# Will this change to a Trainium2 kernel pass its check?

The kernel runs 3 model parts in a row (nomic, lumina, bloom560) on the 8 cores of one Trainium2 chip. It is written with Tile and Bass and kept as a source tree under src/, which a build step joins into one file. The check builds it, runs it in the instruction-level simulator with the race detector on, and compares the outputs with a reference. The source before the change passes.

## The change

~~~diff
--- a/src/lumina/ffn.py
+++ b/src/lumina/ffn.py
@@ -56,7 +56,7 @@
         next(side, None)
     k.t[f"l_hid_free{q % 2}"] = done
     k.section.finish(k.pool, [k.at(f"l_part{q % 2}")], act.now)
-def rows(k, q):
+def rows(k, q, banks=(3, 3)):
     nc, pe, act, dve = k.nc, k.pe, k.act, k.dve
     t0, n = PARTS[q]
     parts, s = k.at(f"l_sum{q}"), k.at("l_s")[:, :, 0 : KB * n]
@@ -70,9 +70,9 @@
     ready = residual(k, q, slice(0, KB), s[:, 0, :], done)[1]
     for half in range(2):
         yield
-        done = turn(k, q, half, 3, ready)
+        done, bank = turn(k, q, half, banks[half], ready), banks[half]
         lane, copy = (act, nc.scalar.copy) if half else (dve, nc.vector.tensor_copy)
-        k.free[3] = lane.do([done], copy, k.at(f"l_rows{q}")[:, 768 * half : 768 * half + 768], k.bank(3, BF)[0:n, 0:768])
+        k.free[bank] = lane.do([done], copy, k.at(f"l_rows{q}")[:, 768 * half : 768 * half + 768], k.bank(bank, BF)[0:n, 0:768])
 def last_rows(k, q):
     nc, pe, act, dve = k.nc, k.pe, k.act, k.dve
     n = PARTS[q][1]
--- a/src/lumina/plan.py
+++ b/src/lumina/plan.py
@@ -15,8 +15,9 @@
     front = pack(
         at, ("l_c6", (128, 6, OWN), F32), ("l_sq6", (128, 6, OWN), BF), ("l_zA", (128, 3, OWN), BF), ("l_zB", (128, 3, OWN), BF),
         *((f"l_{n}{i}", s, t) for i in range(2) for n, s, t in (
-            ("raw", (128, 6, 64), BF), ("ra", (128, 6, 64), BF), ("rb", (128, 6, 64), BF), ("rot", (128, 6, 64), BF),
+            ("raw", (128, 6, 64), BF), ("ra", (128, 6, 64), BF), ("rb", (128, 6, 64), BF),
             ("sqh", (128, 6, 64), BF), ("ss", (128, 6), F32), ("lnh", (128, 6), F32), ("rs", (128, 6), F32))),
+        *((f"l_rot{i}", (128, 6, 64), BF) for i in range(3)),
     )
     attn = pack(at, ("l_pT0", (128, KT, 512), BF), ("l_pT1", (128, KT, 512), BF))
     tail = pack(
--- a/src/lumina/qkv.py
+++ b/src/lumina/qkv.py
@@ -4,6 +4,7 @@
 from src.common.warm import warm
 from src.lumina.config import EPS, HEADS, KT
 EARLY = 3
+LAG = 3
 def products(k, t, half):
     nc, pe, w = k.nc, k.pe, k.at("l_w")
     b0, z = (0, 2, 6)[t % 3], k.at(f"l_zs{'AB'[half]}")
@@ -38,32 +39,33 @@
     scale = act.do([done, k.t.get(f"l_rs_free{i}")], nc.scalar.activation, rs[:], ln[:], EXP, scale=-0.5)
     raw, a, b = (k.at(f"l_{name}{i}")[:].rearrange("p (h n) e -> p h n e", n=2) for name in ("raw", "ra", "rb"))
     cos, sin = (k.at("l_tabs")[:, n, :, t, :].unsqueeze(1).to_broadcast([128, 3, 2, 64]) for n in range(2))
-    done = rotate(k, raw, a, b, a, cos, sin, k.t[f"l_raw{t}"], k.t.get(f"l_rs_free{i}"))
+    dve.wait(k.t.get(f"l_rs_free{i}"))
+    done = rotate(k, raw, a, b, a, cos, sin, k.t[f"l_raw{t}"], None)
     k.t[f"l_raw_free{i}"] = done
-    a, rot = k.at(f"l_ra{i}"), k.at(f"l_rot{i}")
+    a, rot = k.at(f"l_ra{i}"), k.at(f"l_rot{t % LAG}")
     k.t[f"l_rot{t}"] = k.t[f"l_rs_free{i}"] = pool.do(
-        [done, scale, k.t.get(f"l_rot_free{i}"), pool.now], nc.gpsimd.tensor_tensor, rot[:], a[:], rs[:].unsqueeze(2).to_broadcast([128, 6, 64]), MUL)
+        [done, scale, k.t.get(f"l_rot_free{t % LAG}"), pool.now], nc.gpsimd.tensor_tensor, rot[:], a[:], rs[:].unsqueeze(2).to_broadcast([128, 6, 64]), MUL)
 def transpose_heads(k, t):
-    i = t % 2
-    k.t[f"l_rot_free{i}"], k.t["heads"][t] = heads.transpose(k, k.at(f"l_rot{i}"), True, t, 4 + i, k.t[f"l_rot{t}"])
+    i = t % LAG
+    k.t[f"l_rot_free{i}"], k.t["heads"][t] = heads.transpose(k, k.at(f"l_rot{i}"), True, t, 4 + t % 2, k.t[f"l_rot{t}"])
 def run(k, arrived, attention):
     k.t["heads"] = {}
     k.pe.wait(k.t["l_w"], k.t["l_bias"], k.t["l_ones"])
     for t in range(EARLY):
         products(k, t, 0)
-    for t in range(KT + 2):
+    for t in range(KT + LAG):
         if t < KT:
             project_tile(k, t)
             if t == 0:
                 arrived()
-        if t == KT:
+        if t == KT + 1:
             warm(k, 6, 2)
-        if t == KT + 1:
+        if t == KT + 2:
             attention.start(0, 1)
             attention.start(1, 2)
             warm(k, 6, 3)
-        if t > 1:
-            transpose_heads(k, t - 2)
+        if t >= LAG:
+            transpose_heads(k, t - LAG)
         if t < KT:
             rotate_tile(k, t)
 
--- a/src/schedule.py
+++ b/src/schedule.py
@@ -113,11 +113,13 @@
     ffn_part(k, 3, bloom, after(6, l_ffn.rows(k, 2)))
     ex.send("sum3", l_ffn.part(k, 3))
     send_y1(k, ex, 2)
-    ffn_part(k, 4, bloom, drain=bloom, sent="b_part")
+    rows = after(3, l_ffn.rows(k, 3, (3, 4)))
+    ffn_part(k, 4, both(bloom, rows), drain=bloom, sent="b_part")
     ex.send("sum4", l_ffn.part(k, 4))
     ex.send("b_parts", k.at("b_part")[:])
     with section(k, "lumina_rows3", k.act):
-        l_ffn.last_rows(k, 3)
+        for _ in rows:
+            pass
     send_y1(k, ex, 3)
     with section(k, "lumina_rows4"):
         warm(k, 6, 4)
~~~

## Review

The change touches src/lumina/ffn.py, src/lumina/plan.py, src/lumina/qkv.py and src/schedule.py. Which files make up the source tree below src?

~~~text
$ wc -l src/*
    1 src/NAME
   86 src/bloom/attend.py
   22 src/bloom/cache.py
   18 src/bloom/config.py
   54 src/bloom/ffn.py
   15 src/bloom/final.py
   15 src/bloom/first.py
   20 src/bloom/norm.py
   24 src/bloom/plan.py
   19 src/bloom/setup.py
  206 src/build.py
   33 src/common/arena.py
  104 src/common/attn.py
   34 src/common/consts.py
   29 src/common/core.py
   50 src/common/exchange.py
   25 src/common/heads.py
   27 src/common/lanes.py
   15 src/common/linear.py
    6 src/common/names.py
   58 src/common/norm.py
   53 src/common/plan.py
   15 src/common/rotary.py
   24 src/common/section.py
   81 src/common/stream.py
   38 src/common/swiglu.py
    6 src/common/warm.py
    8 src/lumina/attend.py
   21 src/lumina/config.py
  107 src/lumina/ffn.py
   44 src/lumina/fold.py
   21 src/lumina/inputs.py
   25 src/lumina/mod.py
   67 src/lumina/oproj.py
   50 src/lumina/plan.py
   68 src/lumina/qkv.py
   19 src/lumina/z.py
    8 src/main.py
   20 src/nomic/attend.py
   14 src/nomic/config.py
   41 src/nomic/ffn.py
   35 src/nomic/inputs.py
   35 src/nomic/oproj.py
   15 src/nomic/output.py
   24 src/nomic/plan.py
   81 src/nomic/qkv.py
  177 src/schedule.py
 1958 total
~~~

The listing gave 47 files, with src/lumina/ffn.py at 107 lines and src/schedule.py at 177. What does the function rows in src/lumina/ffn.py wait for, and which bank does it name?

~~~text
$ cat -n src/lumina/ffn.py | sed -n '1,80p'
1	from src.bloom import first
2	from src.common.names import ADD, BF, MUL, TANH
3	from src.lumina.config import FB, KB, PARTS
4	from src.lumina.mod import mod
5	def take(k):
6	    k.t["l_ffn"] = {name: [k.stream.take(f"l_{name}") for _ in range(3)] for name in ("gate", "up", "down")}
7	def weights(k, name, b, f):
8	    units = k.t["l_ffn"][name]
9	    return units[f // 4][:, b, f % 4 * 128 : f % 4 * 128 + 128] if name == "down" else units[b // 4][:, b % 4, f * 128 : f * 128 + 128]
10	def part(k, q):
11	    size = 8 * KB * PARTS[q][1]
12	    return k.at(f"l_part{q % 2}")[:, 0:size].rearrange("p (r c) -> p r c", r=8)
13	def hidden(k, q, side):
14	    nc, pe, act, dve = k.nc, k.pe, k.act, k.dve
15	    x, hid = k.at(f"l_h2_{q}")[:].rearrange("p r (b j) -> p b r j", b=KB), k.at(f"l_hid{q % 2}")
16	    act_free, w = k.t.get(f"l_hid_free{q % 2}"), 8 * PARTS[q][1]
17	    for f in range(FB):
18	        i = f % 2
19	        banks, done = (4 + i, 6 + i), []
20	        tanh, silu = k.at(f"l_tanh{i}")[:, 0:w], k.at(f"l_silu{i}")[:, 0:w]
21	        for bank, name in zip(banks, ("gate", "up")):
22	            ps = k.bank(bank)[:, 0:w]
23	            pe.wait(k.free[bank])
24	            for b in range(KB):
25	                inst = nc.tensor.matmul(ps, weights(k, name, b, f), x[:, b], start=b == 0, stop=b == KB - 1)
26	            done.append(pe.tick(inst))
27	            if bank == banks[0]:
28	                t = act.do([done[0], k.t.get(f"l_tanh{i}")], nc.scalar.activation, tanh, ps, TANH, scale=0.5)
29	                s = k.free[bank] = k.t[f"l_tanh{i}"] = dve.do([t], nc.vector.scalar_tensor_tensor, silu, tanh, 1.0, ps, ADD, MUL)
30	            if f < FB - 1 and (w > 128 or bank == banks[1]):
31	                next(side, None)
32	        if (q, f) == (len(PARTS) - 1, FB - 1):
33	            for unit in k.t["l_ffn"]["gate"] + k.t["l_ffn"]["up"]:
34	                k.stream.release(unit, done[1])
35	        k.free[banks[1]] = k.t["l_hid"] = dve.do([s, done[1], act_free], nc.vector.scalar_tensor_tensor, hid[:, f, 0:w], silu, 0.5, ps, MUL, MUL)
36	    next(side, None)
37	def down(k, q, side):
38	    nc, pe, act = k.nc, k.pe, k.act
39	    n = PARTS[q][1]
40	    w, hid = 8 * n, k.at(f"l_hid{q % 2}")
41	    per, out = 512 // w, part(k, q).rearrange("p r (o j) -> p o r j", o=KB)
42	    pe.wait(k.t["l_hid"])
43	    for o in range(0, KB, per):
44	        left = (KB - o) // per - 1
45	        bank = 7 - left % 4
46	        pe.wait(k.free[bank])
47	        for i in range(per):
48	            for b in range(FB):
49	                inst = nc.tensor.matmul(k.bank(bank)[:, w * i : w * i + w], weights(k, "down", b, o + i), hid[:, b, 0:w], start=b == 0, stop=b == FB - 1)
50	        done = pe.tick(inst)
51	        src = k.bank(bank)[:, 0 : w * per].rearrange("p (o r j) -> p o r j", o=per, r=8)
52	        taken = first.part(k, o, per, src, done) if q == 0 and o < 8 else None
53	        k.free[bank] = act.do([done, taken], nc.scalar.copy, out[:, o : o + per], src)
54	        if left == 2:
55	            k.section.finish(act, [k.arena.psum[2]], act.now)
56	        next(side, None)
57	    k.t[f"l_hid_free{q % 2}"] = done
58	    k.section.finish(k.pool, [k.at(f"l_part{q % 2}")], act.now)
59	def rows(k, q):
60	    nc, pe, act, dve = k.nc, k.pe, k.act, k.dve
61	    t0, n = PARTS[q]
62	    parts, s = k.at(f"l_sum{q}"), k.at("l_s")[:, :, 0 : KB * n]
63	    for i in range(4):
64	        dve.do([], nc.vector.tensor_tensor, s[:, i, :], parts[:, i, :], parts[:, i + 4, :], ADD)
65	        if i % 2:
66	            yield
67	    for i, m in ((0, 2), (1, 3), (0, 1)):
68	        done = dve.do([dve.now], nc.vector.tensor_tensor, s[:, i, :], s[:, i, :], s[:, m, :], ADD)
69	    yield
70	    ready = residual(k, q, slice(0, KB), s[:, 0, :], done)[1]
71	    for half in range(2):
72	        yield
73	        done = turn(k, q, half, 3, ready)
74	        lane, copy = (act, nc.scalar.copy) if half else (dve, nc.vector.tensor_copy)
75	        k.free[3] = lane.do([done], copy, k.at(f"l_rows{q}")[:, 768 * half : 768 * half + 768], k.bank(3, BF)[0:n, 0:768])
76	def last_rows(k, q):
77	    nc, pe, act, dve = k.nc, k.pe, k.act, k.dve
78	    n = PARTS[q][1]
79	    parts, w, sums, ready = k.at(f"l_sum{q}"), KB // 2 * n, [], []
80	    for half in range(2):
~~~

The earlier listing gave src/lumina/plan.py 50 lines. How does the plan place front, attn and tail, and which other packs share their bytes?

~~~text
$ cat -n src/lumina/plan.py | sed -n '1,50p'
1	from src.common.arena import pack
2	from src.common.names import BF, F32
3	from src.common.stream import matrix
4	from src.lumina.config import D, KB, KT, MOST, OWN, PARTS
5	def persist(at):
6	    return pack(
7	        at, ("l_cond", (128, 2, 12), F32), ("l_c12", (128, 12), BF), ("l_own", (128, 9), F32), ("l_mod", (128, 8, 9), F32), ("l_scale", (128, 2, 12), F32),
8	        ("l_shift", (128, 12), BF), ("l_xT", (128, 6, OWN), BF), ("l_ln", (128, OWN), F32), ("l_r", (128, OWN), F32),
9	    )
10	def folded(at):
11	    return pack(at, ("l_w", (128, 6, 576), BF), ("l_wt", (128, 576), F32), ("l_bias", (128, 576), BF), ("l_ones", (128, 128), BF))
12	def tables(at):
13	    return pack(at, ("l_cos", (128, KT, 32), BF), ("l_sin", (128, KT, 32), BF), ("l_gain", (128, 2, 64), BF), ("l_tabs", (128, 2, 2, KT, 64), BF))
14	def work(heads, at):
15	    front = pack(
16	        at, ("l_c6", (128, 6, OWN), F32), ("l_sq6", (128, 6, OWN), BF), ("l_zA", (128, 3, OWN), BF), ("l_zB", (128, 3, OWN), BF),
17	        *((f"l_{n}{i}", s, t) for i in range(2) for n, s, t in (
18	            ("raw", (128, 6, 64), BF), ("ra", (128, 6, 64), BF), ("rb", (128, 6, 64), BF), ("rot", (128, 6, 64), BF),
19	            ("sqh", (128, 6, 64), BF), ("ss", (128, 6), F32), ("lnh", (128, 6), F32), ("rs", (128, 6), F32))),
20	    )
21	    attn = pack(at, ("l_pT0", (128, KT, 512), BF), ("l_pT1", (128, KT, 512), BF))
22	    tail = pack(
23	        heads, ("l_res", (128, KB, OWN), F32), *((f"l_h{q}", (128, KB, n), BF) for q, (_, n) in enumerate(PARTS)), ("l_c", (128, KB, OWN), F32),
24	        *((f"l_{n}{i}", (128, 256), F32) for i in range(2) for n in ("tanh", "silu")), *((f"l_hid{i}", (128, 4, 256), BF) for i in range(2)),
25	    )
26	    over = {**pack(tail["l_tanh0"].at, ("l_mT", (128, KB, OWN), BF), ("l_sq", (128, KB, OWN), BF)), **pack(tail["l_h0"].at, ("l_xb", (128, KB, OWN), BF))}
27	    assert tail["l_hid1"].end <= attn["l_pT1"].end and tail["l_res"].end <= at
28	    last = pack(tail["l_c"].at, *((f"l_{n}{i}", (128, KB, MOST), t) for n, t in (("y", F32), ("yT", BF)) for i in range(2)))
29	    sums = pack(tail["l_hid1"].end, ("l_s", (128, 4, KB * MOST), F32))
30	    return {**front, **attn, **tail, **over, **last, **sums}
31	def sums(at):
32	    return pack(at, *((f"l_part{i}", (128, 8 * KB * MOST), BF) for i in range(2)))
33	def loads_mod(ins):
34	    w = ins["lumina_w_mod"]
35	    return [("l_wmod", (128, 4, 384), [(0, w[u * 512 : u * 512 + 512, c * 384 : c * 384 + 384])]) for c in range(3) for u in range(3)]
36	def loads(ins):
37	    qkv = []
38	    for u in range(4):
39	        rows = slice(u * 384, u * 384 + 384)
40	        qkv.append(("l_qkv", (128, 3, 576), [(192 * i, ins[f"lumina_w_{n}"][rows, :]) for i, n in enumerate("kqv")]))
41	    ffn = [unit for n in ("gate", "up", "down") for unit in matrix(f"l_{n}", ins[f"lumina_w_{n}"], 4, 512)]
42	    return qkv, loads_o(ins["lumina_w_o"]), ffn
43	def loads_o(w):
44	    out = []
45	    for c in range(0, D, 512):
46	        for u in range(2):
47	            out.append(("l_o", (128, 4, 512), [((0, 0), w[768 * u : 768 * u + 768, c : c + 512].rearrange("(k q) c -> q k c", q=192)[0:128])]))
48	        pairs = w[:, c : c + 512].rearrange("(m two q) c -> two q m c", two=2, q=192)
49	        out.append(("l_o", (128, 4, 512), [((64 * two, 0), pairs[two, 128:192]) for two in range(2)]))
50	    return out
~~~

Before the change rows puts both halves through bank 3; front grows by one rot buffer, and front and attn share their start address. The hazards are the last part's PSUM, the wait lists, the rot rotation and the memory above front. What do last_rows, residual and turn do?

~~~text
$ cat -n src/lumina/ffn.py | sed -n '76,107p'
76	def last_rows(k, q):
77	    nc, pe, act, dve = k.nc, k.pe, k.act, k.dve
78	    n = PARTS[q][1]
79	    parts, w, sums, ready = k.at(f"l_sum{q}"), KB // 2 * n, [], []
80	    for half in range(2):
81	        total = k.bank(4 + half)[:, 0:w]
82	        pe.wait(k.free[4 + half])
83	        for r in range(8):
84	            inst = nc.tensor.matmul(total, k.ident, parts[:, r, w * half : w * half + w], start=r == 0, stop=r == 7)
85	        sums.append((total, pe.tick(inst)))
86	    for half, (total, done) in enumerate(sums):
87	        k.free[4 + half], done = residual(k, q, slice(6 * half, 6 * half + 6), total, done)
88	        ready.append(done)
89	    for half in range(2):
90	        done = turn(k, q, half, 6 + half, ready[half])
91	        lane, copy = (dve, nc.vector.tensor_copy) if half else (act, nc.scalar.copy)
92	        k.free[6 + half] = lane.do([done], copy, k.at(f"l_rows{q}")[:, 768 * half : 768 * half + 768], k.bank(6 + half, BF)[0:n, 0:768])
93	def residual(k, q, blocks, total, done):
94	    dve, nc, (t0, n), nb = k.dve, k.nc, PARTS[q], blocks.stop - blocks.start
95	    y, yT = (k.at(f"l_{name}{q % 2}")[:, blocks, 0:n] for name in ("y", "yT"))
96	    gate = mod(k, 5)[:, blocks].unsqueeze(2).to_broadcast([128, nb, n])
97	    read = dve.do([done, k.t.get(f"l_y{q % 2}")], nc.vector.tensor_tensor, y, total.rearrange("p (b j) -> p b j", b=nb), gate, MUL)
98	    k.t[f"l_y{q % 2}"] = dve.do([read, k.t.get(f"l_yT{q % 2}")], nc.vector.tensor_tensor, yT, y, k.at("l_res")[:, blocks, t0 : t0 + n], ADD)
99	    return read, k.t[f"l_y{q % 2}"]
100	def turn(k, q, half, bank, ready):
101	    n = PARTS[q][1]
102	    yT, ps = k.at(f"l_yT{q % 2}")[:, :, 0:n], k.bank(bank, BF)[0:n, 0:768]
103	    k.pe.wait(ready, k.free[bank])
104	    for i in range(6):
105	        inst = k.nc.tensor.transpose(ps[:, 128 * i : 128 * i + 128], yT[:, 6 * half + i, :], k.ident)
106	    k.t[f"l_yT{q % 2}"] = done = k.pe.tick(inst)
107	    return done
~~~

The earlier print of src/lumina/ffn.py gave down a choice of banks 7 minus left mod 4. What stands before and after lines 113 to 125 of src/schedule.py in the parts of the Lumina feed-forward stage?

~~~text
$ cat -n src/schedule.py | sed -n '81,160p'
81	def after(n, side):
82	    for _ in range(n):
83	        yield
84	    yield from side
85	def once(n, call):
86	    for _ in range(n):
87	        yield
88	    call()
89	def both(*sides):
90	    while [side for side in sides if next(side, side) is not side]:
91	        yield
92	def lumina_ffn_and_bloom(k, ex):
93	    with section(k, "lumina_ffn0", k.act):
94	        l_ffn.take(k)
95	        l_ffn.hidden(k, 0, once(1, lambda: k.stream.go(None, k.pe.now)))
96	        l_ffn.down(k, 0, iter(()))
97	        k.section.finish(k.pool, [k.at("b_part0")], k.dve.now)
98	    ex.send("b_part0", k.at("b_part0")[:].rearrange("p b t -> p (b t)"))
99	    ex.send("sum0", l_ffn.part(k, 0))
100	    send_h(k, ex, 2)
101	    bloom = after(5, b_attend.steps(k, lambda scored: k.stream.open(BEHIND_SCORES, scored)))
102	    ffn_part(k, 1, bloom, after(7, l_ffn.rows(k, 0)))
103	    ex.send("sum1", l_ffn.part(k, 1))
104	    send_h(k, ex, 3)
105	    send_h(k, ex, 4)
106	    ex.next_group()
107	    ffn_part(k, 2, bloom, after(6, l_ffn.rows(k, 1)), behind=lambda: k.stream.open(BEHIND_H2, k.pe.now), drain=bloom, sent="b_mix")
108	    ex.send("b_mix", k.at("b_mix")[:])
109	    ex.send("sum2", l_ffn.part(k, 2))
110	    send_y1(k, ex, 0)
111	    send_y1(k, ex, 1)
112	    bloom = after(5, b_ffn.steps(k))
113	    ffn_part(k, 3, bloom, after(6, l_ffn.rows(k, 2)))
114	    ex.send("sum3", l_ffn.part(k, 3))
115	    send_y1(k, ex, 2)
116	    ffn_part(k, 4, bloom, drain=bloom, sent="b_part")
117	    ex.send("sum4", l_ffn.part(k, 4))
118	    ex.send("b_parts", k.at("b_part")[:])
119	    with section(k, "lumina_rows3", k.act):
120	        l_ffn.last_rows(k, 3)
121	    send_y1(k, ex, 3)
122	    with section(k, "lumina_rows4"):
123	        warm(k, 6, 4)
124	        l_ffn.last_rows(k, 4)
125	    send_y1(k, ex, 4)
126	    with section(k, "bloom_final"):
127	        final.run(k)
128	    k.nc.scalar.dma_start(k.outs[2][:, :], k.at("b_y2")[:])
129	def ffn_part(k, q, bloom, rows=iter(()), behind=None, drain=iter(()), sent=None):
130	    with section(k, f"lumina_ffn{q}", k.act):
131	        side = both(bloom, rows)
132	        l_ffn.hidden(k, q, side)
133	        if behind:
134	            behind()
135	        l_ffn.down(k, q, side)
136	        for _ in both(rows, drain):
137	            pass
138	        if sent:
139	            k.section.finish(k.pool, [k.at(sent)], k.dve.now)
140	def pieces(q):
141	    t0, n = PARTS[q]
142	    for h in range(2):
143	        a, b = max(t0, 64 * h), min(t0 + n, 64 * h + 64)
144	        if a < b:
145	            yield h, a - 64 * h, slice(a - t0, b - t0)
146	def send_y1(k, ex, q):
147	    y1, mine = k.outs[1][:, :].rearrange("(h r j) c -> h r j c", h=2, r=8), k.at(f"l_rows{q}")
148	    others = ex.outs[f"y1_{q}"].rearrange("(r j) c -> r j c", r=8)[1:, :, 0:1536]
149	    place = lambda h, j, rows: y1[h, :, j : j + rows.stop - rows.start, :]
150	    for h, j, rows in pieces(q):
151	        k.nc.scalar.dma_start(place(h, j, rows)[0], mine[rows, :])
152	    ex.send_to_first(f"y1_{q}", mine[:], lambda: [k.nc.sync.dma_start(place(h, j, rows)[1:], others[:, rows, :]) for h, j, rows in pieces(q)])
153	def store_own_y0(k):
154	    out, y0 = k.outs[0], k.at("n_y0")
155	    for h in range(2):
156	        k.nc.scalar.dma_start(out[256 + 512 * h : 320 + 512 * h, :], y0[0:64, h, :])
157	        k.nc.scalar.dma_start(out[128 * h : 128 * h + 16, :], y0[64:80, h, :])
158	def store_y0(k, ex):
159	    rows, out = ex.outs["y0"].rearrange("(r j) (h c) -> r j h c", r=8, h=2), k.outs[0]
160	    for h in range(2):
~~~

last_rows sums on PE into banks 4 and 5 and turns through 6 and 7, whereas rows sums on DVE into l_s, its first four additions with empty wait lists and the next three waiting on dve.now; what is left of rows 3 runs in lumina_rows3. How does section bind memory and engines?

~~~text
$ cat -n src/common/section.py | sed -n '1,24p'
1	from contextlib import contextmanager
2	class Section:
3	    def __init__(self, k):
4	        self.k, self.done, self.listed, self.counts = k, {}, set(), {}
5	    def mark(self, lane, tensors):
6	        if lane.name not in self.k.marks:
7	            self.k.marks[lane.name] = self.k.tc.alloc_semaphore(f"mark_{lane.name}")
8	        sem = self.k.marks[lane.name]
9	        self.counts[sem] = self.counts.get(sem, 0) + 1
10	        lane.engine.nop().then_inc(sem, 1)
11	        self.done[sem, self.counts[sem]] = [t[:] for t in tensors]
12	        self.listed |= {t.name for t in tensors}
13	    def finish(self, lane, tensors, *tickets):
14	        lane.wait(*tickets)
15	        self.mark(lane, tensors)
16	@contextmanager
17	def section(k, name, by=None):
18	    k.section, lane = s, by = Section(k), by or k.pool
19	    with k.tc.tile_critical(name=name, done=s.done):
20	        yield
21	        lane.wait(k.pe.now, k.act.now, k.dve.now, k.pool.now)
22	        aps = (getattr(x, "bass_ap", None) for inst in k.nc.cur_bb.bb.instructions for x in (*inst.ins, *inst.outs))
23	        used = {ap.tensor.name for ap in aps if ap is not None} - s.listed
24	        s.mark(lane, [t for t in (*k.arena.tensors.values(), *k.arena.psum) if t.name in used])
~~~

Placement in the plan depends on the packing rule. How do pack and the arena round sizes and how do they declare tiles?

~~~text
$ cat -n src/common/arena.py | sed -n '1,33p'
1	from src.common.names import BF, F32
2	SLAB = 212_736
3	BYTES = {BF: 2, F32: 4}
4	class Buffer:
5	    def __init__(self, at, shape, dtype):
6	        self.at, self.shape, self.dtype = at, shape, dtype
7	        n = BYTES[dtype]
8	        for s in shape[1:]:
9	            n *= s
10	        self.end = at + (n + 31) // 32 * 32
11	def pack(at, *rows):
12	    out = {}
13	    for name, shape, dtype in rows:
14	        out[name] = Buffer(at, list(shape), dtype)
15	        at = out[name].end
16	    assert at <= SLAB, f"{name} ends at {at}"
17	    return out
18	def end(plan):
19	    return max(b.end for b in plan.values())
20	class Arena:
21	    def __init__(self, nc, base, plan):
22	        self.nc, self.base, self.plan = nc, base, plan
23	        self.tensors = {}
24	        self.psum = [nc.alloc_psum_tensor(f"banks{i}", [128, 1024], F32) for i in range(0, 8, 2)]
25	        self.bank_free = [None] * 8
26	    def at(self, name):
27	        if name not in self.tensors:
28	            b = self.plan[name]
29	            self.tensors[name] = self.nc.alloc_sbuf_tensor_at(name, b.shape, b.dtype, offset=self.base + b.at)
30	        return self.tensors[name]
31	    def bank(self, i, dtype=F32, n=1):
32	        ap = self.psum[i // 2][:, i % 2 * 512 : (i % 2 + n) * 512]
33	        return ap if dtype == F32 else ap.bitcast(dtype)
~~~

The diff of src/lumina/qkv.py gave only the changed parts. What are products, project_tile and the first half of rotate_tile, including the waits on l_rs_free and l_raw_free?

~~~text
$ cat -n src/lumina/qkv.py | sed -n '1,68p'
1	from src.common import heads
2	from src.common.names import ADD, EXP, LN, MUL, SQUARE, X
3	from src.common.rotary import rotate
4	from src.common.warm import warm
5	from src.lumina.config import EPS, HEADS, KT
6	EARLY = 3
7	def products(k, t, half):
8	    nc, pe, w = k.nc, k.pe, k.at("l_w")
9	    b0, z = (0, 2, 6)[t % 3], k.at(f"l_zs{'AB'[half]}")
10	    both = k.bank(b0, n=2)
11	    if half == 0:
12	        pe.wait(k.free[b0], k.free[b0 + 1])
13	    for n in range(2):
14	        cols, out = slice(288 * n, 288 * n + 288), both[:, 224 + 288 * n : 512 + 288 * n]
15	        if half == 0:
16	            nc.tensor.matmul(out, k.at("l_ones")[:], k.at("l_bias")[:, cols], start=True, stop=False)
17	        for i in range(3):
18	            inst = nc.tensor.matmul(out, z[:, t, i * 128 : i * 128 + 128], w[:, 3 * half + i, cols], start=False, stop=half == 1 and i == 2)
19	    return inst, b0, both
20	def project_tile(k, t):
21	    nc, pe, act = k.nc, k.pe, k.act
22	    if t >= EARLY:
23	        products(k, t, 0)
24	    inst, b0, both = products(k, t, 1)
25	    done = pe.tick(inst)
26	    i = t % 2
27	    kq = both[:, 224:608].rearrange("p (n h e) -> p n h e", n=2, e=64)
28	    mixed = lambda ap: ap.rearrange("p (h n) e -> p n h e", n=2)
29	    act.wait(done, k.t.get(f"l_ss_free{i}"), k.t.get(f"l_raw_free{i}"))
30	    k.t[f"l_sq{t}"] = act.tick(nc.scalar.activation(mixed(k.at(f"l_sqh{i}")[:]), kq, SQUARE))
31	    k.t[f"l_raw{t}"] = act.tick(nc.scalar.copy(mixed(k.at(f"l_raw{i}")[:]), kq))
32	    k.free[b0] = k.free[b0 + 1] = act.tick(nc.scalar.copy(k.at("v")[:, t, :, 0:64], both[:, 608:800].rearrange("p (h e) -> p h e", h=HEADS)))
33	def rotate_tile(k, t):
34	    nc, act, dve, pool, i = k.nc, k.act, k.dve, k.pool, t % 2
35	    ss, ln, rs = k.at(f"l_ss{i}"), k.at(f"l_lnh{i}"), k.at(f"l_rs{i}")
36	    k.t[f"l_ss_free{i}"] = summed = dve.do([k.t[f"l_sq{t}"]], nc.vector.tensor_reduce, ss[:], k.at(f"l_sqh{i}")[:], X, ADD)
37	    done = act.do([summed], nc.scalar.activation, ln[:], ss[:], LN, scale=1.0 / 64, bias=k.eps[EPS])
38	    scale = act.do([done, k.t.get(f"l_rs_free{i}")], nc.scalar.activation, rs[:], ln[:], EXP, scale=-0.5)
39	    raw, a, b = (k.at(f"l_{name}{i}")[:].rearrange("p (h n) e -> p h n e", n=2) for name in ("raw", "ra", "rb"))
40	    cos, sin = (k.at("l_tabs")[:, n, :, t, :].unsqueeze(1).to_broadcast([128, 3, 2, 64]) for n in range(2))
41	    done = rotate(k, raw, a, b, a, cos, sin, k.t[f"l_raw{t}"], k.t.get(f"l_rs_free{i}"))
42	    k.t[f"l_raw_free{i}"] = done
43	    a, rot = k.at(f"l_ra{i}"), k.at(f"l_rot{i}")
44	    k.t[f"l_rot{t}"] = k.t[f"l_rs_free{i}"] = pool.do(
45	        [done, scale, k.t.get(f"l_rot_free{i}"), pool.now], nc.gpsimd.tensor_tensor, rot[:], a[:], rs[:].unsqueeze(2).to_broadcast([128, 6, 64]), MUL)
46	def transpose_heads(k, t):
47	    i = t % 2
48	    k.t[f"l_rot_free{i}"], k.t["heads"][t] = heads.transpose(k, k.at(f"l_rot{i}"), True, t, 4 + i, k.t[f"l_rot{t}"])
49	def run(k, arrived, attention):
50	    k.t["heads"] = {}
51	    k.pe.wait(k.t["l_w"], k.t["l_bias"], k.t["l_ones"])
52	    for t in range(EARLY):
53	        products(k, t, 0)
54	    for t in range(KT + 2):
55	        if t < KT:
56	            project_tile(k, t)
57	            if t == 0:
58	                arrived()
59	        if t == KT:
60	            warm(k, 6, 2)
61	        if t == KT + 1:
62	            attention.start(0, 1)
63	            attention.start(1, 2)
64	            warm(k, 6, 3)
65	        if t > 1:
66	            transpose_heads(k, t - 2)
67	        if t < KT:
68	            rotate_tile(k, t)
~~~

The plan lines show front and attn share their start address, so a live rot tile may share bytes with attn. What values have OWN, KT, KB, MOST and PARTS for placing them?

~~~text
$ cat -n src/lumina/config.py | sed -n '1,21p'
1	ALL8 = ("core_a", "core_b", "hbm")
2	SHARDS = {
3	    "lumina_w_mod": (None, ALL8),
4	    "lumina_b_mod": (ALL8,),
5	    "lumina_w_q": (None, ALL8),
6	    "lumina_w_k": (None, ALL8),
7	    "lumina_w_v": (None, ALL8),
8	    "lumina_w_gate": (None, ALL8),
9	    "lumina_w_up": (None, ALL8),
10	    "lumina_w_down": (ALL8,),
11	}
12	T, D, FF = 1024, 1536, 4096
13	KB = D // 128
14	FB = 4
15	HEADS = 3
16	QT = KT = 8
17	ITEMS = ((0, 0, 1), (0, 1, 4), (0, 4, 8), (1, 0, 4), (1, 4, 8), (2, 0, 4), (2, 4, 6), (2, 6, 8))
18	OWN = 128
19	PARTS = ((0, 16), (16, 32), (48, 32), (80, 32), (112, 16))
20	MOST = max(n for _, n in PARTS)
21	EPS = 1e-6
~~~

The lines of run show attention.start called with the last transpose still unissued. Which tiles, banks and waits does start use in the attention, and what orders the first probability writes?

~~~text
$ cat -n src/common/attn.py | sed -n '1,80p'
1	from src.common.names import EXP, MAX, MUL, X
2	from src.common.warm import warm
3	class Attention:
4	    def __init__(self, k, prefix, items, kt, ready, mix, finish):
5	        self.items, self.ready, self.mix, self.finish = items, ready, mix, finish
6	        self.nc, self.k, self.l, self.kt = k.nc, k, k, kt
7	        self.b = {n: k.at(n) for n in ("qT", "kT", "v")}
8	        for n in ("part", "negm", "recip", f"{prefix}_pT"):
9	            self.b[n[-2:] if n[-2:] == "pT" else n] = [k.at(f"{n}{i}") for i in range(2)]
10	        self.bank, self.free = k.bank, k.free
11	        self.s_turn = self.t_turn = 0
12	        self.maxed, self.exped, self.pt_free, self.negm_free = {}, {}, {}, {}
13	        self.scores = {i: self.score_steps(i) for i in range(len(items))}
14	    def score_steps(self, i):
15	        h, t0, t1 = self.items[i]
16	        pe, dve = self.l.pe, self.l.dve
17	        nk = self.kt * 128
18	        part, negm = self.b["part"][i % 2], self.b["negm"][i % 2]
19	        chunks = [(c, min(512, nk - c)) for c in range(0, nk, 512)]
20	        for j, (c, w) in enumerate(chunks):
21	            for t in range(t0, t1):
22	                bank = self.s_turn % 3
23	                self.s_turn += 1
24	                pe.wait(self.free[bank], *self.ready, *(ticket for tile in (t, *range(c // 128, (c + w) // 128)) for ticket in self.k.t["heads"][tile]))
25	                done = pe.tick(self.nc.tensor.matmul(self.bank(bank)[:, 0:w], self.b["qT"][:, h, t * 128 : t * 128 + 128], self.b["kT"][:, h, c : c + w], start=True, stop=True))
26	                dve.wait(done)
27	                self.free[bank] = dve.tick(self.nc.vector.tensor_reduce(part[:, t - t0, j : j + 1], self.bank(bank)[:, 0:w], X, MAX))
28	                yield
29	        dve.wait(dve.now, self.negm_free.get(i % 2))
30	        self.maxed[i] = dve.tick(self.nc.vector.tensor_reduce(negm[:, 0 : t1 - t0], part[:, 0 : t1 - t0, 0 : len(chunks)], X, MAX, negate=True))
31	    def max_rows(self, i):
32	        h, t0, t1 = self.items[i]
33	        pe, act = self.l.pe, self.l.act
34	        bank = 3 + self.t_turn % 3
35	        self.t_turn += 1
36	        pe.wait(self.free[bank], self.maxed[i])
37	        for t in range(t0, t1):
38	            done = pe.tick(self.nc.tensor.matmul(self.bank(bank)[64:65, (t - t0) * 128 : (t - t0) * 128 + 128], self.b["negm"][i % 2][:, t - t0 : t - t0 + 1], self.k.ident, start=True, stop=True))
39	        self.negm_free[i % 2] = done
40	        act.wait(done)
41	        self.free[bank] = self.rows = act.tick(self.nc.scalar.copy(self.b["qT"][64:65, h, t0 * 128 : t1 * 128], self.bank(bank)[64:65, 0 : (t1 - t0) * 128]))
42	    def exp_step(self, i, b):
43	        h, t0, t1 = self.items[i]
44	        pe, act = self.l.pe, self.l.act
45	        w = (t1 - t0) * 128
46	        bank = 3 + self.t_turn % 3
47	        self.t_turn += 1
48	        pe.wait(self.free[bank])
49	        done = pe.tick(self.nc.tensor.matmul(self.bank(bank)[:, 0:w], self.b["kT"][:, h, b * 128 : b * 128 + 128], self.b["qT"][:, h, t0 * 128 : t1 * 128], start=True, stop=True))
50	        act.wait(done, self.pt_free.get(i % 2) if b == 0 else None)
51	        self.exped[i] = self.free[bank] = act.tick(self.nc.scalar.activation(self.b["pT"][i % 2][:, b, 0:w], self.bank(bank)[:, 0:w], EXP, scale=0.125))
52	    def value_steps(self, i):
53	        h, t0, t1 = self.items[i]
54	        pe, dve, n = self.l.pe, self.l.dve, t1 - t0
55	        bank = 6 + i % 2
56	        out = self.bank(bank)[:, 0 : n * 65].rearrange("p (t e) -> p t e", t=n)
57	        pe.wait(self.free[bank], self.exped[i])
58	        for t in range(n):
59	            for b in range(self.kt):
60	                inst = self.nc.tensor.matmul(out[:, t, :], self.b["pT"][i % 2][:, b, t * 128 : t * 128 + 128], self.b["v"][:, b, h, :], start=b == 0, stop=b == self.kt - 1)
61	            if t == n - 1:
62	                self.pt_free[i % 2] = done = pe.tick(inst)
63	            yield
64	        recip = self.b["recip"][i % 2]
65	        dve.wait(done)
66	        got = dve.tick(self.nc.vector.reciprocal(recip[:, 0:n], out[:, :, 64]))
67	        dve.wait(got)
68	        mixed = self.free[bank] = dve.tick(self.nc.vector.tensor_tensor(self.mix(h, t0, t1), out[:, :, 0:64], recip[:, 0:n].unsqueeze(2).to_broadcast([128, n, 64]), MUL))
69	        yield
70	        self.finish(self.items[i], mixed)
71	    def start(self, i, n):
72	        for _ in range(n):
73	            next(self.scores[i])
74	    def run(self):
75	        n, pe = len(self.items), self.l.pe
76	        for _ in self.scores[0]:
77	            warm(self.k, 5, 1)
78	        scores = self.begin_scores(1)
79	        self.max_rows(0)
80	        for i in range(n):
~~~

The previous reads left open what heads.transpose does. What body does it hold in src/common/heads.py?

~~~text
$ grep -rnE . src/common/heads.py
1:def fill(k):
2:    nc, dve, pool = k.nc, k.dve, k.pool
3:    dve.do([], nc.vector.memset, k.at("qT")[64:128, :, :], 0.0)
4:    zeroed = dve.do([], nc.vector.memset, k.at("kT")[64:128, :, :], 0.0)
5:    pool.do([zeroed, pool.now], nc.gpsimd.memset, k.at("kT")[64:65, :, :], 1.0)
6:    k.t["ones"] = pool.do([pool.now], nc.gpsimd.memset, k.at("v")[:, :, :, 64:65], 1.0)
7:    k.t["zeroed"] = zeroed
8:def clear_max(k):
9:    k.t["zeroed"] = k.pool.do([k.pe.now, k.pool.now], k.nc.gpsimd.memset, k.at("qT")[64:65, :, :], 0.0)
10:def transpose(k, rot, both, t, bank, ready):
11:    nc, pe, cols = k.nc, k.pe, slice(t * 128, t * 128 + 128)
12:    ps = k.bank(bank, rot.dtype)[:, 0:384].rearrange("p (h c) -> p h c", h=3)
13:    pe.wait(ready, k.free[bank])
14:    if both:
15:        for h in range(3):
16:            inst = nc.tensor.transpose(ps[:, h, :], rot[:, 2 * h : 2 * h + 2, :].rearrange("p n e -> p (n e)"), k.ident)
17:        copies = ((k.at("kT")[0:64, :, cols], ps[0:64]), (k.at("qT")[0:64, :, cols], ps[64:128]))
18:    else:
19:        nc.tensor.transpose(ps[:, 0, :], rot[:, 0:2, :].rearrange("p n e -> p (n e)"), k.ident)
20:        inst = nc.tensor.transpose(ps[0:64, 1, :], rot[:, 2, :], k.ident)
21:        copies = ((k.at("kT")[0:64, 0::2, cols], ps[0:64, 0:2]), (k.at("kT")[0:64, 1, cols], ps[64:128, 0]))
22:    done = pe.tick(inst)
23:    first = k.dve.do([done], nc.vector.tensor_copy, *copies[0])
24:    k.free[bank] = last = k.act.do([done, first], nc.scalar.copy, *copies[1])
25:    return done, (first, last)
~~~

The rotation received its ticket as a last argument before the change. On which engines does rotate run, and where does that last argument take effect?

~~~text
$ grep -rnE . src/common/rotary.py
1:from src.common.names import ADD, MUL
2:def rotate(k, x, a, b, out, cos, sin, ready, free):
3:    nc, dve = k.nc, k.dve
4:    halves = lambda ap: [ap[:, :, :, 0:32], ap[:, :, :, 32:64]]
5:    dve.wait(ready)
6:    if cos.shape[3] == 64:
7:        dve.tick(nc.vector.tensor_tensor(a, x, cos, MUL))
8:    else:
9:        wide = lambda ap: ap.rearrange("p h n (two i) -> p (h n) two i", two=2)
10:        dve.tick(nc.vector.tensor_tensor(wide(a), wide(x), cos, MUL))
11:    for to, other, s in zip(halves(b), reversed(halves(x)), halves(sin)):
12:        done = dve.tick(nc.vector.tensor_tensor(to, other, s, MUL))
13:    dve.wait(done, free)
14:    flat = lambda ap: ap.rearrange("p h n e -> p (h n e)")
15:    return dve.tick(nc.vector.tensor_tensor(flat(out), flat(a), flat(b), ADD))
~~~

Only exp_step in these lines writes l_pT, after every head is turned. What does the check report for the changed kernel?

## Verdict

1. The change gives rot three tiles, delays the head transposes to t-3, and sums part 3 on DVE inside lumina_ffn4.
2. ra: DVE copies of transpose t-2 used to stand before rotate t, covering Pool's read of ra. They no longer do. dve.wait on l_rs_free now precedes the first product and replaces that order.
3. rot: rot_free is keyed t % 3 on both sides, and transpose t-3 is issued before rotate t, so neither race nor cycle arises. lnh: DVE waits for l_sq t, an ACT count above exp t-2, before LN t.
4. Memory: front ends at 6144 + 2*3936 + 768 = 14784, inside l_pT1's end at 16384. exp_step writes l_pT, in run, after scores that await all head copies.
5. ffn4 has w = 128: hidden gives 3 + 1 side steps, down gives 3, total 7. after(3) leaves four for rows, ending at residual. Both turns fall in lumina_rows3, so bank 4 is not touched after the early psum[2] mark; turn waits for free[4], and last_rows 4 for its copy.
6. The ra overwrite weighed most; it is covered. Likely no hazard fires.

Forecast: passes.

## The check

~~~text
tile_stack_nomic_lumina_bloom560.py: 45 modules, 1803 lines
Relative error of output 0 in the simulator: 3.199e-03
Relative error of output 1 in the simulator: 3.838e-03
Relative error of output 2 in the simulator: 6.006e-03
1 passed
~~~

## What the pass rests on

The check passed, with relative errors 3.199e-03, 3.838e-03 and 6.006e-03. The choice falls on the DVE wait before rotate. What does the check report when this wait alone is gone?

dve.wait on l_rs_free in rotate_tile holds DVE until Pool has finished rot t-2, which reads l_ra of the same parity. Since rotate now receives None, no other ticket in rotate covers that read, and the DVE copy of transpose t-3 covers only rot t-3. Without the wait, the cosine product of tile 2 overwrites l_ra0 while Pool may still read it for tile 0.

~~~diff
--- a/src/lumina/qkv.py
+++ b/src/lumina/qkv.py
@@ -39,7 +39,6 @@
     scale = act.do([done, k.t.get(f"l_rs_free{i}")], nc.scalar.activation, rs[:], ln[:], EXP, scale=-0.5)
     raw, a, b = (k.at(f"l_{name}{i}")[:].rearrange("p (h n) e -> p h n e", n=2) for name in ("raw", "ra", "rb"))
     cos, sin = (k.at("l_tabs")[:, n, :, t, :].unsqueeze(1).to_broadcast([128, 3, 2, 64]) for n in range(2))
-    dve.wait(k.t.get(f"l_rs_free{i}"))
     done = rotate(k, raw, a, b, a, cos, sin, k.t[f"l_raw{t}"], None)
     k.t[f"l_raw_free{i}"] = done
     a, rot = k.at(f"l_ra{i}"), k.at(f"l_rot{t % LAG}")
~~~

The build likely succeeds, and the simulator likely stops with a RaceCondition on l_ra0 or l_ra1, between the DVE tensor_tensor write in rotate at src/common/rotary.py line 7 and the Pool read in rotate_tile.

~~~text
tile_stack_nomic_lumina_bloom560.py: 45 modules, 1802 lines
E   concourse.bass_interp.WorkerRaceCondition: Worker process crashed during simulation: 1 (exit code 1), 2 (exit code 1), 3 (exit code 1), 4 (exit code 1), 5 (exit code 1), 6 (exit code 1), 7 (exit code 1), 8 (exit code 1)
E   Worker 1 raised bass_rust.RaceCondition: Single-core race (core 0)
E   WRITE(timed_kernel/l_ra0_2825) without proper synchronization with prior op READ(timed_kernel/l_ra0_2825) which is Pool instruction #41, but this WRITE is only synchronized with Pool instructions through #40.
E   Prior Instruction I-2836 :  PL TensorTensor wait:S[DMAHOSTGEN0_88]>=32 out=[dt.bfloat16@timed_kernel/l_rot0_2833_set:[[384, 128], [1, 384]]] in=[dt.bfloat16@timed_kernel/l_ra0_2825_set:[[384, 128], [1, 384]], dt.float32@timed_kernel/l_rs0_2818_set:[[6, 128], [1, 6], [0, 64]]] op=AluOpType.mult  update:S[pool]++1 layer=timed_kernel
E   Current Instruction I-2889 : DVE TensorTensor wait:S[act]>=172 out=[dt.bfloat16@timed_kernel/l_ra0_2825_set:[[384, 128], [1, 384]]] in=[dt.bfloat16@timed_kernel/l_raw0_2794_set:[[384, 128], [1, 384]], dt.bfloat16@timed_kernel/l_tabs_1574_set+128:[[2048, 128], [0, 3], [512, 2], [1, 64]]] op=AluOpType.mult  update:S[dve]++1 layer=timed_kernel
E   Prior READ AP: PhysicalAccessPattern(ap=[[384, 128], [1, 384]], offset=0, dtype=dt.bfloat16, dynamic_ap_info=None, memref='timed_kernel/l_ra0_2825', memsetref='timed_kernel/l_ra0_2825_set', shape_register=None, bass_ap=None)
E   Current WRITE AP: PhysicalAccessPattern(ap=[[384, 128], [1, 384]], offset=0, dtype=dt.bfloat16, dynamic_ap_info=None, memref='timed_kernel/l_ra0_2825', memsetref='timed_kernel/l_ra0_2825_set', shape_register=None, bass_ap=None)
E   Shadow view of prior READ:1840
E   Shadow view of current WRITE:1840
E   Prior Instruction Traceback:
E     File "test_sim_stack_nomic_lumina_bloom560.py", line 1161, in test_tile_stack_nomic_lumina_bloom560
E       _rtest()
E     File "test_sim_stack_nomic_lumina_bloom560.py", line 867, in test_tile_stack_nomic_lumina_bloom560
E       _ret = tile_stack_nomic_lumina_bloom560_kernel(tc, ins, outs)
E     File "src/main.py:8, in tile_stack_nomic_lumina_bloom560_kernel
E       schedule__run(tc, ins, outs)
E     File "src/schedule.py:177, in schedule__run
E       schedule__lumina(k, ex)
E     File "src/schedule.py:57, in schedule__lumina
E       lumina_qkv__run(k, lambda: k.stream.go("b_qk", k.pe.now), attention)
E     File "src/lumina/qkv.py:69, in lumina_qkv__run
E       lumina_qkv__rotate_tile(k, t)
E     File "src/lumina/qkv.py:45, in lumina_qkv__rotate_tile
E       k.t[f"l_rot{t}"] = k.t[f"l_rs_free{i}"] = pool.do(
E     File "src/common/lanes.py:17, in do
E       return self.tick(call(*args, **kw))
E   Current Instruction Traceback:
E     File "test_sim_stack_nomic_lumina_bloom560.py", line 1161, in test_tile_stack_nomic_lumina_bloom560
E       _rtest()
E     File "test_sim_stack_nomic_lumina_bloom560.py", line 867, in test_tile_stack_nomic_lumina_bloom560
E       _ret = tile_stack_nomic_lumina_bloom560_kernel(tc, ins, outs)
E     File "src/main.py:8, in tile_stack_nomic_lumina_bloom560_kernel
E       schedule__run(tc, ins, outs)
E     File "src/schedule.py:177, in schedule__run
E       schedule__lumina(k, ex)
E     File "src/schedule.py:57, in schedule__lumina
E       lumina_qkv__run(k, lambda: k.stream.go("b_qk", k.pe.now), attention)
E     File "src/lumina/qkv.py:69, in lumina_qkv__run
E       lumina_qkv__rotate_tile(k, t)
E     File "src/lumina/qkv.py:42, in lumina_qkv__rotate_tile
...
E     File "src/common/rotary.py:7, in common_rotary__rotate
E       dve.tick(nc.vector.tensor_tensor(a, x, cos, common_names__MUL))
E   caused by RuntimeError: in instruction I-2889: OpDebugInfo(OpDebugInfoData { op_name: None, tensorizer_id: None, filename: Some("tile_stack_nomic_lumina_bloom560.py"), lineno: Some(1263), bass_funcname: Some("common_rotary__rotate"), kernel_name: Some("test_tile_stack_nomic_lumina_bloom560:timed_kernel"), 
E   (The other workers' errors are in this exception's `raised`, and on stderr.)
1 failed
~~~

## Why

In src/lumina/qkv.py, rotate_tile now calls dve.wait on l_rs_free before rotate, so DVE overwrites l_ra of one parity after Pool's read two tiles earlier. Before the change, the DVE copy in transpose_heads(t - 2) preceded rotate_tile(t) and followed that read through PE's wait on l_rot. With LAG = 3 the copy ahead is that of t - 3. Removing the wait gave a RaceCondition on l_ra0: DVE's write was synchronized with Pool through instruction 40, while the read was 41. The runs do not isolate the third l_rot tile, the placement in src/lumina/plan.py, or rows 3 and bank 4.

In these runs, the cosine product's overwrite of l_ra held where DVE had first waited for Pool's read two tiles earlier, directly or through a transpose, and failed where neither wait preceded it.

Read before the verdict: src/lumina/ffn.py:1-80, src/lumina/plan.py:1-50, src/lumina/ffn.py:76-107, src/schedule.py:81-160, src/common/section.py:1-24, src/common/arena.py:1-33, src/lumina/qkv.py:1-68, src/lumina/config.py:1-21, src/common/attn.py:1-80.
